# Will this change to a Trainium2 kernel pass its check?

The kernel runs 4 model parts in a row (aimv2, gmlpb, mamba370, rnnt) on the 8 cores of one Trainium2 chip. It is written with Tile and Bass and kept as a source tree under src/, which a build step joins into one file. The check builds it, runs it in the instruction-level simulator with the race detector on, and compares the outputs with a reference. The source before the change passes.

## The change

~~~diff
--- a/src/common/norms.py
+++ b/src/common/norms.py
@@ -1,9 +1,9 @@
 from src.common.dims import ACT
-def rstd(k, out, var, ready=()):
+def rstd(k, out, var, ready=(), scale=1.0):
     nc, act = k.nc, k.act
     for lane, count in ready:
         lane.hold(nc.scalar, count)
-    act(nc.scalar.activation(out, var, ACT.Ln, bias=k["eps"][0:out.shape[0], :]))
+    act(nc.scalar.activation(out, var, ACT.Ln, bias=k["eps"][0:out.shape[0], :], scale=scale))
     act.hold(nc.scalar)
     return act(nc.scalar.activation(out, out, ACT.Exp, scale=-0.5))
 def moments(k, out, room, pieces):
--- a/src/common/outputs.py
+++ b/src/common/outputs.py
@@ -16,11 +16,14 @@
     out = [k.nc.dram_tensor(name, [rows, cols], BF16) for name, rows, cols, _ in sets]
     exchange.to_first(k, *[(g[:], [(place(g[:]), src) for place, src in parts]) for g, (*_, parts) in zip(out, sets)])
     return out
-def store(k, out, g, pieces=1):
+def store(k, out, g, pieces=1, by=16):
     n = g.shape[0] // pieces
     with k.tc.If(k.core == 0):
         for i in range(pieces):
-            k.nc.sync.dma_start(out=out[n * i:n * i + n, :], in_=g[n * i:n * i + n, :])
+            to, fro = out[n * i:n * i + n, :], g[n * i:n * i + n, :]
+            if by:
+                to, fro = (t.rearrange("(a b) f -> b a f", b=by) for t in (to, fro))
+            k.nc.sync.dma_start(out=to, in_=fro)
 def run(k, after):
     outs = k.outs
     with k.tc.issue_after(after.ins):
@@ -32,5 +35,5 @@
     store(k, outs[0][768:1280, :], rest)
     store(k, outs[2], y2, 2)
     y3, = gather(k, ("y3_all", 480, 512, _halves(k["y3"])))
-    store(k, outs[3], y3)
+    store(k, outs[3], y3, by=None)
 
--- a/src/gmlpb/dense_out.py
+++ b/src/gmlpb/dense_out.py
@@ -1,7 +1,7 @@
 from src.common.dims import ABC, ALU
 from src.common.pe import warm
 from src.common.section import finished, section
-from src.mamba370.own import norm_in
+from src.mamba370.own import norm_in, turned
 from src.mamba370.weights import tap_diagonals
 def dense_out(k):
     nc, pe, dve = k.nc, k.pe, k.dve
@@ -25,7 +25,9 @@
         c = dve(nc.vector.tensor_tensor(y[:], k.bank[5][0:ABC, :], k["y0_0"][:, 0:512], ALU.add))
         finished(k, "y1", (dve, c))
         warm(k, k.bank[4], 8)
+        added = c
         finished(k, "send4", (dve, norm_in(k, c, k.bank[6])))
+        turned(k, added, k.bank[0])
         tap_diagonals(k)
         warm(k, k.bank[4], 10)
 
--- a/src/mamba370/own.py
+++ b/src/mamba370/own.py
@@ -1,5 +1,5 @@
-from src.common.dims import AB, ACT, ALU
-from src.common.pe import flip, flip_out
+from src.common.dims import AB, ACT, ALU, BF16
+from src.common.pe import flip, flip_out, mm
 from src.common.norms import rstd
 from src.common.section import finished
 from src.common.vectors import column
@@ -21,31 +21,54 @@
         gained.append(k.dve(nc.vector.tensor_tensor(k["mg"][:, f], m[:], g[:, f].unsqueeze(2).to_broadcast([128, 8, AB]), ALU.mult)))
         squared.append(k.act(nc.scalar.activation(k["sq"][:, f], m[:], ACT.Square)))
     return gained, squared
+def turned(k, ready, bank):
+    k.dve.hold(k.nc.tensor, ready)
+    view, c = flip(k, bank, k["y1"][0:AB, :], AB, 4)
+    k.pe.hold(k.nc.scalar, c)
+    return k.act(k.nc.scalar.copy(k["y1T"][:], view))
 def sums(k, squared, bank):
-    nc, pe, st = k.nc, k.pe, k["mstats"]
+    nc, pe = k.nc, k.pe
     k.act.hold(nc.tensor, squared)
     for q in range(16):
-        last = nc.tensor.matmul(bank[0:AB, 0:1], k["sq"][:, q // 8, q % 8, :], k["ones"][:, 0:1], start=q == 0, stop=q == 15)
+        last = nc.tensor.matmul(bank[:, 0:AB], k["ones"][:], k["sq"][:, q // 8, q % 8, :], start=q == 0, stop=q == 15)
     c = pe(last)
     finished(k, "sq", (k.act, squared), (pe, c))
-    pe.hold(nc.vector, c)
-    c = k.dve(nc.vector.tensor_scalar(st[0:AB, 4:5], bank[0:AB, 0:1], 1 / INNER, None, ALU.mult))
-    return rstd(k, st[0:AB, 5:6], st[0:AB, 4:5], [(k.dve, c)])
-def w_out(k, n, gained, scale, bank):
+    return rstd(k, k["mrs"][:], bank[:, 0:AB], [(pe, c)], 1 / INNER)
+def _pair(bank):
+    return bank[:, 0:2 * AB].rearrange("p (t a) -> p t a", t=2)
+def w_out(k, n, gained, banks):
     nc, pe = k.nc, k.pe
-    for q in range(16):
-        if q % 8 == 0:
-            k.dve.hold(nc.tensor, gained[q // 8])
+    for f in range(2):
+        for t in range(4):
+            k.dve.hold(nc.tensor, gained[f])
             k.stream.ready(nc.tensor, f"mwo{n}0", f"mwo{n}1")
-        tile = 2 * (q % 8) + q // 8
-        last = nc.tensor.matmul(bank[0:AB, :], k["mg"][:, q // 8, q % 8, :], k[f"mwo{n}{tile // 8}"][:, tile % 8, :], start=q == 0, stop=q == 15)
-        if q == 15:
-            c = pe(last)
-            for h in range(2):
-                k.stream.release(f"mwo{n}{h}", pe, c)
-            pe.hold(nc.vector, c)
-            scale()
-            c = k.dve(nc.vector.scalar_tensor_tensor(k["y2"][:, 512 * n:512 * n + 512], bank[0:AB, :], k["mstats"][0:AB, 5:6], k["y1"][0:AB, :], ALU.mult, ALU.add))
-            finished(k, "y2", (k.dve, c))
-        yield
+            for c in range(8):
+                tile = 2 * c + f
+                w = k[f"mwo{n}{tile // 8}"][:, tile % 8, 128 * t:128 * t + 128]
+                last = mm(k, _pair(banks[t // 2])[:, t % 2], w, k["mg"][:, f, c, :], f == t % 2 == c == 0, f == 1 and c == 7)
+            if f:
+                pe(last)
+            yield
+    for h in range(2):
+        k.stream.release(f"mwo{n}{h}", pe, pe.n)
+def add(k, n, scale, banks, count):
+    nc, dve, done = k.nc, k.dve, []
+    rs = k["mrs"][:].unsqueeze(1).to_broadcast([128, 2, AB])
+    k.act.hold(nc.vector, scale)
+    for h in range(2):
+        part, tiles = k["mpart"][:, 2 * h:2 * h + 2], slice(2 * h, 2 * h + 2)
+        k.pe.hold(nc.vector, count - 2 + 2 * h)
+        dve(nc.vector.tensor_tensor(part, _pair(banks[h]), rs, ALU.mult))
+        dve.hold(nc.vector)
+        done.append(dve(nc.vector.tensor_tensor(k[f"y2T{n}"][:, tiles], part, k["y1T"][:, tiles], ALU.add)))
+    return done
+def rows(k, n, ready, bank):
+    k.dve.hold(k.nc.tensor, ready)
+    ps = bank[:].bitcast(BF16)
+    for t in range(4):
+        last = k.nc.tensor.transpose(ps[0:AB, 128 * t:128 * t + 128], k[f"y2T{n}"][:, t, :], k["ident"][:])
+    return k.pe(last)
+def rows_out(k, n, count, bank):
+    k.pe.hold(k.nc.vector, count)
+    finished(k, "y2", (k.dve, k.dve(k.nc.vector.tensor_copy(k["y2"][:, 512 * n:512 * n + 512], bank[:].bitcast(BF16)[0:AB, 0:512]))))
 
--- a/src/mamba370/plan.py
+++ b/src/mamba370/plan.py
@@ -38,5 +38,9 @@
     "mg": (W + 24576, [128, 2, CORES, AB], BF16),
     "sq": (W + 26624, [128, 2, CORES, AB], BF16),
     "y2": (W + 22528, [AB, DIM], BF16),
+    "y1T": (W + 19712, [128, 4, AB], BF16),
+    "mrs": (W + 28672, [128, AB], F32),
+    "mpart": (W + 28928, [128, 4, AB], F32),
+    **{f"y2T{n}": (W + 29952 + 512 * n, [128, 4, AB], BF16) for n in range(2)},
 }
 
--- a/src/rnnt/drive.py
+++ b/src/rnnt/drive.py
@@ -1,19 +1,17 @@
 from src.common.dims import A, ALU
-from src.common.pe import flip, flip_out, mm
+from src.common.pe import mm
 from src.common.vectors import column
 GATES = (("r", 0, 3), ("n", 2, 5), ("z", 1, 7))
 def drive(k, ready):
-    nc, pe, dve, xT = k.nc, k.pe, k.dve, k["rxT"]
-    dve.hold(nc.tensor, ready)
-    view, c = flip(k, k.bank[2], k["y2"][0:A, 0:512], A, 4)
-    dve.hold(nc.tensor, flip_out(k, xT[:], view, c))
+    nc, pe, dve, xT = k.nc, k.pe, k.dve, k["y2T0"]
     k.stream.ready(nc.tensor, "rin0", "rin1")
     bias, done = column(k, "rnnt_b_in", 12), {}
     for name, gate, bank in GATES:
         out = k.bank[bank][:, 0:4 * A].rearrange("p (t a) -> p t a", t=4)
         for t in range(4):
             for kt in range(4):
-                last = mm(k, out[:, t], k[f"rin{kt // 2}"][:, kt % 2, gate, 128 * t:128 * t + 128], xT[:, kt, :], kt == 0, kt == 3)
+                dve.hold(nc.tensor, ready[kt // 2])
+                last = mm(k, out[:, t], k[f"rin{kt // 2}"][:, kt % 2, gate, 128 * t:128 * t + 128], xT[:, kt, 0:A], kt == 0, kt == 3)
         pe.hold(nc.vector, pe(last))
         done[name] = dve(nc.vector.tensor_tensor(k[f"drive_{name}"][:], out, bias[:, 4 * gate:4 * gate + 4].unsqueeze(2).to_broadcast([128, 4, A]), ALU.add))
     for h in range(2):
--- a/src/rnnt/last.py
+++ b/src/rnnt/last.py
@@ -15,27 +15,38 @@
         k.dve.hold(nc.gpsimd, gained[1])
         padded = k.pool(nc.gpsimd.memset(k["trC"][:], 0.0))
         state = loop.first(k, k.bank[5])
-        first = Feed(own.w_out(k, 0, gained, lambda: k.act.hold(nc.vector, scale), k.bank[2]))
-        first.take(8)
+        first = Feed(own.w_out(k, 0, gained, (k.bank[2], k.bank[7])))
+        first.take(4)
         scale = own.sums(k, squared[1], k.bank[1])
         nc.scalar.preload_act_table_set(SIGMOID)
         first.drain()
-        ready = k.dve.n
+        ready = own.add(k, 0, scale, (k.bank[2], k.bank[7]), k.pe.n)
         loop.early(k, state)
         driven = drive(k, ready)
         k.pool.hold(nc.vector, padded)
-        half = []
-        rest = Feed(own.w_out(k, 1, gained, lambda: None, k.bank[3]))
+        rest = Feed(own.w_out(k, 1, gained, (k.bank[3], k.bank[7])))
+        at = {}
         def between(i):
+            if i == 0:
+                at["rows0"] = own.rows(k, 0, ready[1], k.bank[2])
+            rest.take(2)
+            if i == 4:
+                at["sums"] = k.pe.n
+            if i == 6:
+                at["rows1"] = own.rows(k, 1, at["added"], k.bank[5])
             if i == 7:
-                half.append(residual(k, 0, k.dve.n))
-            else:
-                rest.take(2)
+                at["half"] = residual(k, 0, k.dve.n)
         def after(i):
-            if i == 8:
-                statistics(k, 0, half[0])
+            if i == 0:
+                own.rows_out(k, 0, at["rows0"], k.bank[2])
             if i == 1:
                 rest_out(k, k.bank[0])
+            if i == 5:
+                at["added"] = own.add(k, 1, scale, (k.bank[3], k.bank[7]), at["sums"])[1]
+            if i == 6:
+                own.rows_out(k, 1, at["rows1"], k.bank[5])
+            if i == 8:
+                statistics(k, 0, at["half"])
         end = loop.loop(k, driven, between, after)
         nc.scalar.preload_act_table_set(LN_EXP)
         end = mlp(k, end)
--- a/src/rnnt/plan.py
+++ b/src/rnnt/plan.py
@@ -2,7 +2,6 @@
 from src.common.arena import WORK as W
 from src.common.dims import A, BF16, F32, SEQ
 PLAN = {
-    "rxT": (W + 41760, [128, 4, A], BF16),
     "drive_r": (W + 42272, [128, 4, A], BF16),
     "drive_z": (W + 42752, [128, 4, A], BF16),
     "drive_n": (W + 43232, [128, 4, A], F32),
~~~

## Review

The first question is where src/mamba370/plan.py places the tiles near the new y1T, mrs, mpart and y2T0/y2T1, and how large W-relative neighbours are.

~~~text
$ cat -n src/mamba370/plan.py | sed -n '1,50p'
1	from src.common.arena import EXTRA, RECV
2	from src.common.arena import WORK as W
3	from src.common.dims import AB, BF16, CORES, F32
4	from src.mamba370.config import DIM, T
5	PLAN = {
6	    "dtap": (W + 41728, [128, 16, 128], BF16),
7	    "hn": (W + 16896, [AB, 512], BF16),
8	    "mjunk": (W + 17920, [AB, 512], BF16),
9	    "send4": (W + 18944, [128, 4, AB], BF16),
10	    "mstats": (W + 64896, [128, 8], F32),
11	    "recv4": (RECV + 8704, [128, CORES, 4, AB], BF16),
12	    "mhT": (W + 20448, [128, 4, T], BF16),
13	    "pre": (W + 24544, [128, 4, 516], BF16),
14	    "u": (W + 28672, [128, 4, T], BF16),
15	    "zs": (W + 9728, [128, 2, T], BF16),
16	    **{n: (EXTRA + 64 * i, [128, 4, 4], F32) for i, n in enumerate(("xb", "ab", "da", "runp"))},
17	    "parts": (EXTRA + 256, [128, 4, 12], BF16),
18	    "run3": (W + 47872, [12, T], BF16),
19	    "th0": (W + 49920, [128, T], BF16),
20	    "th1": (W + 50944, [128, T], BF16),
21	    "runc": (W + 51968, [128, 4, 4], F32),
22	    "dtc": (W + 52032, [128, 4, 4], F32),
23	    "vd": (W + 52096, [128, 4, 4, 64], BF16),
24	    "gtd": (W + 54144, [128, 4, 128], BF16),
25	    "gto": (W + 55168, [128, 768], BF16),
26	    "fdd0": (W + 56704, [128, 4, 128], BF16),
27	    "fdo0": (W + 57728, [128, 768], BF16),
28	    "fdo1": (W + 16896, [128, 768], BF16),
29	    "fdd1": (W + 18432, [128, 4, 128], BF16),
30	    "dg": (W + 59264, [128, 4, 128], F32),
31	    **{f"ltd{i}": (W + 61312 + 1024 * i, [128, 4, 128], BF16) for i in range(2)},
32	    **{f"lto{i}": (W + (63360 if i == 0 else 8192), [128, 768], BF16) for i in range(2)},
33	    "mix": (W + 6144, [128, T], F32),
34	    "send5_0": (EXTRA + 6144, [128, CORES, AB], BF16),
35	    "send5_1": (EXTRA + 7168, [128, CORES, AB], BF16),
36	    "recv5_0": (RECV + 12800, [128, CORES, AB], BF16),
37	    "recv5_1": (RECV + 13824, [128, CORES, AB], BF16),
38	    "mg": (W + 24576, [128, 2, CORES, AB], BF16),
39	    "sq": (W + 26624, [128, 2, CORES, AB], BF16),
40	    "y2": (W + 22528, [AB, DIM], BF16),
41	}
~~~

src/mamba370/plan.py puts send4 at W+18944, mhT at W+20448, pre at W+24544, u at W+28672, fdd1 at W+18432 and mg at W+24576. Which tiles of the other plans lie at W+19712 to W+20448 or W+28672 to W+31000, and what are A, AB and ABC?

~~~text
$ grep -rnE '\(W \+ ?(1[5-9]|2|3[01])[0-9]{3}|\(W \+ [^0-9]|\(W,|^(A|AB|ABC|B|C|SEQ|CORES)\b.*=|A, *B|WORK|RECV =|EXTRA =' src
src/aimv2/config.py:8:CLASSES = [(0, 0, 480, "send1a", 0, 8, 0, A), (0, 480, 32, "send1a", 0, 8, A, B), (1, 0, 256, "send1a", 0, 8, AB, C),
src/aimv2/plan.py:3:from src.common.arena import WORK as W
src/aimv2/plan.py:7:    "hT": (W, [128, 8, T], BF16),
src/aimv2/plan.py:8:    "wqkv": (W + 20480, [128, 8, 3, 128], BF16),
src/aimv2/plan.py:9:    "qT": (W + 26624, [128, T], BF16),
src/aimv2/plan.py:10:    "kT": (W + 29184, [128, T], BF16),
src/aimv2/plan.py:11:    "v": (W + 31744, [128, 10, 132], BF16),
src/aimv2/plan.py:30:    "x1_0": (W, [ABC, DIM], F32),
src/aimv2/plan.py:37:    "stats2": (W + 15424, [128, 16], F32),
src/common/arena.py:6:RECV = 6 * KB
src/common/arena.py:7:WORK = 22 * KB
src/common/arena.py:11:EXTRA = RING + SLOT * SLOTS
src/common/dims.py:4:CORES = 8
src/common/dims.py:7:A, B, C, D = 60, 4, 32, 64
src/common/dims.py:8:AB, ABC, OWN = A + B, A + B + C, A + B + C + D
src/common/exchange.py:3:CORES = [list(range(8))]
src/gmlpb/plan.py:2:from src.common.arena import WORK as W
src/gmlpb/plan.py:8:    "y1": (W + 15552, [ABC, DIM], BF16),
src/gmlpb/plan.py:9:    "wposT": (W + 20480, [ABC, CORES, T], BF16),
src/mamba370/plan.py:2:from src.common.arena import WORK as W
src/mamba370/plan.py:7:    "hn": (W + 16896, [AB, 512], BF16),
src/mamba370/plan.py:8:    "mjunk": (W + 17920, [AB, 512], BF16),
src/mamba370/plan.py:9:    "send4": (W + 18944, [128, 4, AB], BF16),
src/mamba370/plan.py:12:    "mhT": (W + 20448, [128, 4, T], BF16),
src/mamba370/plan.py:13:    "pre": (W + 24544, [128, 4, 516], BF16),
src/mamba370/plan.py:14:    "u": (W + 28672, [128, 4, T], BF16),
src/mamba370/plan.py:28:    "fdo1": (W + 16896, [128, 768], BF16),
src/mamba370/plan.py:29:    "fdd1": (W + 18432, [128, 4, 128], BF16),
src/mamba370/plan.py:32:    **{f"lto{i}": (W + (63360 if i == 0 else 8192), [128, 768], BF16) for i in range(2)},
src/mamba370/plan.py:38:    "mg": (W + 24576, [128, 2, CORES, AB], BF16),
src/mamba370/plan.py:39:    "sq": (W + 26624, [128, 2, CORES, AB], BF16),
src/mamba370/plan.py:40:    "y2": (W + 22528, [AB, DIM], BF16),
src/rnnt/plan.py:2:from src.common.arena import WORK as W
src/rnnt/plan.py:3:from src.common.dims import A, BF16, F32, SEQ
~~~

How does src/rnnt/last.py order w_out, sums, drive, the loop and the banks around them?

~~~text
$ cat -n src/rnnt/last.py | sed -n '1,60p'
1	from src.aimv2.down import rest_out
2	from src.common.dims import LN_EXP, SIGMOID
3	from src.common.pe import Feed
4	from src.common.section import behind, finished, section
5	from src.mamba370 import own
6	from src.rnnt import loop
7	from src.rnnt.drive import drive
8	from src.rnnt.mlp import mlp, residual, statistics
9	def last(k):
10	    nc = k.nc
11	    with section(k, "last"):
12	        k.stream.issue("rdn1")
13	        nc.scalar.preload_act_table_set(LN_EXP)
14	        gained, squared = own.gains_out(k)
15	        k.dve.hold(nc.gpsimd, gained[1])
16	        padded = k.pool(nc.gpsimd.memset(k["trC"][:], 0.0))
17	        state = loop.first(k, k.bank[5])
18	        first = Feed(own.w_out(k, 0, gained, lambda: k.act.hold(nc.vector, scale), k.bank[2]))
19	        first.take(8)
20	        scale = own.sums(k, squared[1], k.bank[1])
21	        nc.scalar.preload_act_table_set(SIGMOID)
22	        first.drain()
23	        ready = k.dve.n
24	        loop.early(k, state)
25	        driven = drive(k, ready)
26	        k.pool.hold(nc.vector, padded)
27	        half = []
28	        rest = Feed(own.w_out(k, 1, gained, lambda: None, k.bank[3]))
29	        def between(i):
30	            if i == 7:
31	                half.append(residual(k, 0, k.dve.n))
32	            else:
33	                rest.take(2)
34	        def after(i):
35	            if i == 8:
36	                statistics(k, 0, half[0])
37	            if i == 1:
38	                rest_out(k, k.bank[0])
39	        end = loop.loop(k, driven, between, after)
40	        nc.scalar.preload_act_table_set(LN_EXP)
41	        end = mlp(k, end)
42	        finished(k, "y3", (k.dve, end))
43	        behind(k)
~~~

src/rnnt/last.py lines 14 to 39 show the old w_out filling bank 2, sums bank 1 and the rest bank 3; the first grep gave AB as 64 and ABC as 96. Which banks does src/rnnt/loop.py write and read at each step, and which waits stand before them?

~~~text
$ cat -n src/rnnt/loop.py | sed -n '1,80p'
1	from src.common.dims import ACT, ALU, SEQ, STEPS
2	from src.common.pe import flip, mm
3	R, N, Z = 4, 1, 6
4	BACK = ((R, 1), (N, 0), (Z, 2))
5	def _sums(bank):
6	    return bank[:, 0:4 * SEQ].rearrange("p (t b) -> p t b", t=4)
7	def _slot(t, i):
8	    return t[:, :, SEQ * i:SEQ * i + SEQ]
9	def _back(k, bank, gate, state, fresh):
10	    out = _sums(k.bank[bank])
11	    for t in range(4):
12	        for kt in range(4):
13	            last = mm(k, out[:, t], k[f"rback{kt // 2}"][:, kt % 2, gate, 128 * t:128 * t + 128], state[:, kt, :], fresh and t == kt == 0, kt == 3)
14	    return k.pe(last)
15	def _drive(k, bank, name, i, start=True):
16	    return mm(k, _sums(k.bank[bank]), k["ident"][:], _slot(k[f"drive_{name}"], i), start)
17	def first(k, bank):
18	    nc, dve = k.nc, k.dve
19	    view, c = flip(k, bank, k["h0"][:], SEQ, 4)
20	    k.pe.hold(nc.vector, c)
21	    dve(nc.vector.tensor_copy(k["h0T"][:], view))
22	    return dve(nc.vector.tensor_copy(k["state0"][:], view))
23	def early(k, ready):
24	    k.dve.hold(k.nc.tensor, ready)
25	    k.stream.ready(k.nc.tensor, "rback0", "rback1")
26	    return {bank: _back(k, bank, gate, k["h0T"], True) for bank, gate in BACK if bank != N}
27	def loop(k, driven, between, after):
28	    nc, pe, act, dve = k.nc, k.pe, k.act, k.dve
29	    rg, zg, ng, rn, rn2, gap, part = (k[n] for n in ("rg", "zg", "ng", "rn", "rn2", "gap", "part"))
30	    read, moved = {}, 0
31	    for i in range(STEPS):
32	        old, new = k[f"state{i % 2}"], k[f"state{1 - i % 2}"]
33	        state = _slot(k["trC"], i - 1) if i else k["h0T"]
34	        done = {}
35	        for bank, gate in BACK:
36	            name = {R: "r", Z: "z"}.get(bank)
37	            if name and i:
38	                act.hold(nc.tensor, read[bank])
39	                _drive(k, bank, name, i)
40	            dve.hold(nc.tensor, moved)
41	            if name and not i:
42	                dve.hold(nc.tensor, driven[name])
43	                done[bank] = pe(_drive(k, bank, name, 0, False))
44	            else:
45	                done[bank] = _back(k, bank, gate, state, not name)
46	        pe.hold(nc.scalar, done[R])
47	        read[R] = act(nc.scalar.activation(rg[:], _sums(k.bank[R]), ACT.Sigmoid))
48	        act.hold(nc.vector, read[R])
49	        pe.hold(nc.vector, done[N])
50	        dve(nc.vector.tensor_tensor(rn[:], rg[:], _sums(k.bank[N]), ALU.mult))
51	        dve.hold(nc.vector)
52	        c = dve(nc.vector.tensor_tensor(rn2[:], rn[:], _slot(k["drive_n"], i), ALU.add))
53	        dve.hold(nc.scalar, c)
54	        c = act(nc.scalar.activation(ng[:], rn2[:], ACT.Tanh))
55	        pe.hold(nc.scalar, done[Z])
56	        read[Z] = act(nc.scalar.activation(zg[:], _sums(k.bank[Z]), ACT.Sigmoid))
57	        act.hold(nc.vector, c)
58	        dve(nc.vector.tensor_tensor(gap[:], old[:], ng[:], ALU.subtract))
59	        act.hold(nc.vector, read[Z])
60	        dve.hold(nc.vector)
61	        dve(nc.vector.tensor_tensor(part[:], zg[:], gap[:], ALU.mult))
62	        dve.hold(nc.vector)
63	        moved = dve(nc.vector.tensor_tensor(_slot(k["trC"], i), ng[:], part[:], ALU.add))
64	        if i + 1 < STEPS:
65	            dve(nc.vector.tensor_tensor(new[:], ng[:], part[:], ALU.add))
66	        between(i)
67	        after(i)
68	    for h in range(2):
69	        k.stream.release(f"rback{h}", pe, pe.n)
70	    return moved
~~~

How do mm, flip, flip_out, Feed and warm in src/common/pe.py count and wait on the tensor engine?

~~~text
$ cat -n src/common/pe.py | sed -n '1,70p'
1	from src.common.dims import ALU, BF16
2	def mm(k, out, lhsT, rhs, start, stop=False):
3	    return k.nc.tensor.matmul(out, lhsT, rhs, start=start, stop=stop, skip_group_check=True)
4	def flip(k, bank, src, n, tiles, width=128):
5	    step = 1024 // tiles
6	    ps = bank[:].bitcast(BF16).rearrange("p (t n) -> p t n", n=step)
7	    for t in range(tiles):
8	        last = k.nc.tensor.transpose(ps[0:width, t, 0:n], src[:, width * t:width * t + width], k["ident"][0:n, 0:n])
9	    return ps[0:width, :, 0:n], k.pe(last)
10	def flip_out(k, out, view, count, cols=None):
11	    k.pe.hold(k.nc.vector, count)
12	    if cols is None:
13	        return k.dve(k.nc.vector.tensor_copy(out, view))
14	    tiles = view.shape[1]
15	    for t in range(tiles):
16	        c = k.dve(k.nc.vector.tensor_scalar(out[:, t, :], view[:, t, :], cols[:, t:t + 1], cols[:, tiles + t:tiles + t + 1], ALU.mult, ALU.add))
17	    return c
18	class Feed:
19	    def __init__(self, *pieces):
20	        self.queue = list(pieces)
21	    def add(self, *pieces):
22	        self.queue += pieces
23	    def take(self, n=1):
24	        for i in range(n):
25	            while self.queue:
26	                try:
27	                    next(self.queue[0])
28	                    break
29	                except StopIteration:
30	                    self.queue.pop(0)
31	            else:
32	                return i
33	        return n
34	    def drain(self):
35	        while self.take():
36	            pass
37	def warm(k, bank, n, columns=512):
38	    for _ in range(n):
39	        last = k.nc.tensor.matmul(bank[:, 0:columns], k["ones"][:], k["ones"][:, 0:1].to_broadcast([128, columns]), start=True, stop=True)
40	    return k.pe(last)
~~~

loop.py lines 3 to 70 use banks 4, 1 and 6, the first add's count is taken after the four pe increments of f=1, the second add's at step 4; pe.py lines 4 to 9 show flip taking no wait of its own. Open hazards: bytes under y1T, mrs, mpart, y2T; bank 0 after turned; banks 2, 5, 7; y2 readers; rxT's removal; the output DMA. What other W or EXTRA tiles does src/aimv2/plan.py place?

~~~text
$ grep -rnE '\(W[,+ ]|\(EXTRA|\(STATS|rxT|\["y2"\]|y2T|mrs|bank\[0\]|turned' src
src/aimv2/norm.py:10:        self.k, self.freed, self.turned, self.banks = k, {}, {}, banks
src/aimv2/norm.py:26:            k.pe.hold(nc.vector, self.turned[i - XN])
src/aimv2/norm.py:32:        self.view, self.turned[i] = flip(k, self.banks[i % 2], k[f"xn{i % XN}"], 128, 8)
src/aimv2/norm.py:36:            k.pe.hold(k.nc.scalar, self.turned[i])
src/aimv2/norm.py:39:            self.drained[i] = (k.dve, flip_out(k, out, self.view, self.turned[i]))
src/aimv2/project.py:53:    view, c = flip(k, k.bank[0], h1[:], 128, 4)
src/aimv2/plan.py:7:    "hT": (W, [128, 8, T], BF16),
src/aimv2/plan.py:8:    "wqkv": (W + 20480, [128, 8, 3, 128], BF16),
src/aimv2/plan.py:9:    "qT": (W + 26624, [128, T], BF16),
src/aimv2/plan.py:10:    "kT": (W + 29184, [128, T], BF16),
src/aimv2/plan.py:11:    "v": (W + 31744, [128, 10, 132], BF16),
src/aimv2/plan.py:12:    "garows": (W + 34400, [8, 128], BF16),
src/aimv2/plan.py:13:    "ga": (W + 34400 + 256, [128, 8], F32),
src/aimv2/plan.py:14:    "stats1": (W + 34688, [128, 2, 16], F32),
src/aimv2/plan.py:15:    "junk": (W + 34816, [128, DIM], BF16),
src/aimv2/plan.py:16:    **{f"xn{i}": (W + 36864 + 2048 * i, [128, DIM], BF16) for i in range(XN)},
src/aimv2/plan.py:17:    **{f"xt{i}": (W + 45056 + 2048 * i, [128, DIM], BF16) for i in range(TILES)},
src/aimv2/plan.py:18:    **{f"pT{i}": (W + 38912 + 1024 * i, [128, 512], BF16) for i in range(PT)},
src/aimv2/plan.py:19:    "diag": (W + 47104, [128, 4, 128], BF16),
src/aimv2/plan.py:20:    "nmb0": (W + 48128, [128, 512], BF16),
src/aimv2/plan.py:21:    "nmb1": (W + 49152, [128, 512], BF16),
src/aimv2/plan.py:22:    "mixn": (W + 50176, [128, 4, 128], BF16),
src/aimv2/plan.py:24:    "send1b": (EXTRA + 6144, [128, 8, D], BF16),
src/aimv2/plan.py:30:    "x1_0": (W, [ABC, DIM], F32),
src/aimv2/plan.py:31:    "x1_1": (W + 4096, [128, 512], F32),
src/aimv2/plan.py:32:    "h2_0": (W + 6144, [ABC, DIM], BF16),
src/aimv2/plan.py:33:    "h2_1": (W + 8192, [128, 512], BF16),
src/aimv2/plan.py:34:    "h2T": (W + 9216, [128, 8, OWN], BF16),
src/aimv2/plan.py:35:    "y0_0": (W + 12352, [ABC, DIM], BF16),
src/aimv2/plan.py:36:    "y0_1": (W + 14400, [128, 512], BF16),
src/aimv2/plan.py:37:    "stats2": (W + 15424, [128, 16], F32),
src/aimv2/plan.py:38:    "hid": (W + 32768, [128, 22, OWN], BF16),
src/aimv2/plan.py:39:    "sg0": (W + 39808, [128, 3, OWN], BF16),
src/aimv2/plan.py:40:    "sg1": (W + 40768, [128, 3, OWN], BF16),
src/aimv2/plan.py:41:    "xo_0": (W + 59136, [ABC, DIM], BF16),
src/aimv2/plan.py:42:    "xo_1": (W + 61184, [128, 512], BF16),
src/aimv2/plan.py:43:    "gm_0": (W + 62208, [ABC, DIM], BF16),
src/aimv2/plan.py:44:    "gm_1": (W + 64256, [128, 512], BF16),
src/aimv2/dense.py:66:            turned = turn.copy(nc.vector, k.dve)
src/aimv2/dense.py:68:        finished(k, ["wposT", "bank0", "bank1"], turned, (k.pe, last))
(117 lines in all)
~~~

Which lines in src/mamba370 name banks by index, so that writers and readers of banks 0, 2, 5 and 7 can be paired?

~~~text
$ grep -rnE 'bank\[|banks\b' src/mamba370
src/mamba370/mix.py:4:    def __init__(self, k, banks, sums):
src/mamba370/mix.py:5:        self.k, self.banks, (self.rows, self.columns) = k, banks, sums
src/mamba370/mix.py:9:        bank = self.banks[h % 2]
src/mamba370/mix.py:12:        c = k.pe(nc.tensor.matmul(bank[:], k["heads"][:, h:h + 1].to_broadcast([12, 128]), k["run3"][:], start=True, stop=True))
src/mamba370/mix.py:23:            last = nc.vector.tensor_scalar(k["dg"][:, a, :], bank[:, 128 * a:128 * a + 128], rc[:, a, h:h + 1], 0.0, ALU.add, ALU.min)
src/mamba370/mix.py:29:            last = nc.scalar.activation(k[f"fdo{i}"][:, lo:lo + cols], bank[:, 128 * a + 128:512], ACT.Exp, bias=rc[:, a, h:h + 1])
src/mamba370/link.py:6:    ps = bank[:].bitcast(BF16)
src/mamba370/link.py:14:def links(k, ready, banks):
src/mamba370/link.py:18:    places = ((banks[0], 0), (banks[1], 0), (banks[2], 0), (banks[1], 384))
src/mamba370/link.py:23:        counts[a] = pe(nc.tensor.matmul(bank[:, at:at + T - t0], k["u"][:, 2, t0:t0 + 128], k["u"][:, 3, t0:T], start=True, stop=True))
src/mamba370/link.py:27:        last = dve(nc.vector.tensor_tensor(k["gtd"][:, a, :], bank[:, at:at + 128], k["causal"][:], ALU.mult))
src/mamba370/link.py:32:        copied = act(nc.scalar.copy(k["gto"][:, lo:lo + n], bank[:, at + 128:at + 128 + n]))
src/mamba370/project.py:14:    def __init__(self, k, banks, conv_banks):
src/mamba370/project.py:15:        self.k, self.ring, self.conv_ring, self.evac, self.turned = k, Ring(banks), Ring(conv_banks), {}, 0
src/mamba370/project.py:20:            last = k.nc.tensor.matmul(bank[0:m, :], k["wf"][:, kt, lo:lo + m], k["mhT"][:, kt, :], start=kt == 0, stop=kt == 3)
src/mamba370/project.py:27:        n = lane(copy(k["pre"][:, f, 4:516], bank[:]))
src/mamba370/project.py:35:            last = nc.tensor.matmul(bank[:], k["dtap"][:, 4 * f + j, :], k["pre"][:, f, 1 + j:513 + j], start=j == 0, stop=j == 3)
src/mamba370/project.py:45:        c = k.act(k.nc.scalar.activation(th[:], bank[:], ACT.Tanh))
src/mamba370/project.py:47:        self.last[self.turned % 2] = n = k.dve(k.nc.vector.scalar_tensor_tensor(out, th[:], 1.0, bank[:], ALU.add, ALU.mult))
src/mamba370/sequence.py:13:        p = Project(k, k.bank[1:3], k.bank[3:5])
src/mamba370/sequence.py:16:        ready = step_sizes(k, k.bank[6])
src/mamba370/sequence.py:26:        mix = Mix(k, [k.bank[5], k.bank[6]], running_sum(k, ready, k.bank[6], k.bank[0]))
src/mamba370/sequence.py:35:        got, copied = link.links(k, [(k.dve, p.u[3]), (k.act, mix.rows), *p.evac.values()], [k.bank[1], k.bank[2], k.bank[0]])
src/mamba370/sequence.py:39:        first_sums(k, 1, k.bank[7], 8)
src/mamba370/sequence.py:44:        vd = link.values(k, p.u[1], k.bank[1])
src/mamba370/sequence.py:45:        gated = p.gate(0, k.bank[2])
src/mamba370/sequence.py:46:        rest = Feed(rest_sums(k, k.bank[0], 0, 22))
src/mamba370/sequence.py:48:        mix.acc = k.bank[3:5]
src/mamba370/sequence.py:57:        p.gate(1, k.bank[2])
src/mamba370/sequence.py:71:        first_out(k, 1, k.bank[7])
src/mamba370/steps.py:10:            last = nc.tensor.matmul(bank[:, 4 * r:4 * r + 4], k["mhT"][:, kt, 128 * r:128 * r + 128], k["wf"][:, kt, DT:DT + 4], start=kt == 0, stop=kt == 3)
src/mamba370/steps.py:12:    c = dve(nc.vector.tensor_tensor(xb[:], bank[:, 0:16].rearrange("p (r h) -> p r h", r=4), wide(k["hdt"][:, 0, :]), ALU.add))
src/mamba370/steps.py:29:    nc.tensor.matmul(bank[:, 16:32], k["causalf"][:], da, start=True, stop=False, skip_group_check=True)
src/mamba370/steps.py:31:        last = nc.tensor.matmul(bank[:, 32 - 4 * r:32], k["onef"][:].to_broadcast([128, 128]), da[:, 0:4 * r], start=False, stop=r == 1, skip_group_check=True)
src/mamba370/steps.py:33:    total = bank[:, 16:32].rearrange("p (r h) -> p r h", r=4)
src/mamba370/steps.py:42:    rows = row_bank[:].bitcast(BF16)
src/mamba370/own.py:28:        last = nc.tensor.matmul(bank[0:AB, 0:1], k["sq"][:, q // 8, q % 8, :], k["ones"][:, 0:1], start=q == 0, stop=q == 15)
src/mamba370/own.py:32:    c = k.dve(nc.vector.tensor_scalar(st[0:AB, 4:5], bank[0:AB, 0:1], 1 / INNER, None, ALU.mult))
src/mamba370/own.py:41:        last = nc.tensor.matmul(bank[0:AB, :], k["mg"][:, q // 8, q % 8, :], k[f"mwo{n}{tile // 8}"][:, tile % 8, :], start=q == 0, stop=q == 15)
src/mamba370/own.py:48:            c = k.dve(nc.vector.scalar_tensor_tensor(k["y2"][:, 512 * n:512 * n + 512], bank[0:AB, :], k["mstats"][0:AB, 5:6], k["y1"][0:AB, :], ALU.mult, ALU.add))
~~~

The grep shows src/mamba370/sequence.py handing bank 7 to first_sums and first_out at lines 39 and 71, and bank 0 to running_sum, links and rest_sums at lines 26, 35 and 46. Where in src/mamba370/sequence.py do these uses of banks 0 and 7 stand?

~~~text
$ cat -n src/mamba370/sequence.py | sed -n '1,80p'
1	from src.aimv2.down import first_out, first_sums, rest_sums
2	from src.common.pe import Feed
3	from src.common.section import behind, finished, section
4	from src.mamba370 import link
5	from src.mamba370.mix import Mix
6	from src.mamba370.project import Project, in_order
7	from src.mamba370.steps import running_sum, softplus, step_sizes
8	from src.rnnt.loads import biases
9	EXP = "exp_and_others"
10	def sequence(k):
11	    nc = k.nc
12	    with section(k, "mamba_sequence"):
13	        p = Project(k, k.bank[1:3], k.bank[3:5])
14	        for lane, c in in_order(k):
15	            lane.hold(nc.tensor, c)
16	        ready = step_sizes(k, k.bank[6])
17	        k.pe.hold(nc.sync)
18	        k.stream.issue("rback0")
19	        rows = biases(k, k.io[0])
20	        k.stream.issue("mwo10")
21	        nc.scalar.preload_act_table_set(EXP)
22	        p.tile(2, nc.vector, k.dve)
23	        ready = softplus(k, ready)
24	        p.tile(3, nc.scalar, k.act)
25	        p.tile(0, nc.vector, k.dve)
26	        mix = Mix(k, [k.bank[5], k.bank[6]], running_sum(k, ready, k.bank[6], k.bank[0]))
27	        k.pool.hold(nc.tensor)
28	        p.conv(2)
29	        p.tile(1, nc.scalar, k.act)
30	        mix.spread(0)
31	        p.conv(3)
32	        mix.fade(0)
33	        mix.spread(1)
34	        p.conv(0)
35	        got, copied = link.links(k, [(k.dve, p.u[3]), (k.act, mix.rows), *p.evac.values()], [k.bank[1], k.bank[2], k.bank[0]])
36	        p.conv(1)
37	        finished(k, "pre", (k.pe, k.pe.n))
38	        mix.spread(2)
39	        first_sums(k, 1, k.bank[7], 8)
40	        mix.fade(1)
41	        mix.join(0)
42	        k.dve.hold(nc.tensor, got)
43	        k.act.hold(nc.tensor, copied)
44	        vd = link.values(k, p.u[1], k.bank[1])
45	        gated = p.gate(0, k.bank[2])
46	        rest = Feed(rest_sums(k, k.bank[0], 0, 22))
47	        rest.take(2)
48	        mix.acc = k.bank[3:5]
49	        mix.product(0, vd)
50	        mix.fade(2)
51	        mix.spread(3)
52	        mix.join(1)
53	        rest.take(2)
54	        mix.product(1, vd)
55	        mix.fade(3)
56	        k.dve.hold(nc.tensor, gated)
57	        p.gate(1, k.bank[2])
58	        k.stream.release("wf", k.pe, k.pe.n)
59	        k.stream.issue("mwo11")
60	        mix.join(2)
61	        first = mix.finish(0, nc.gpsimd, k.pool)
62	        rest.take(2)
63	        mix.product(2, vd)
64	        rest.take(2)
65	        mix.join(3)
66	        mix.product(3, vd)
67	        end = mix.finish(1, nc.vector, k.dve)
68	        finished(k, ["bo", "bmd"], (k.io[0], rows))
69	        finished(k, "send5_0", (k.pool, first))
70	        finished(k, "send5_1", (k.dve, end))
71	        first_out(k, 1, k.bank[7])
72	        behind(k)
73	        rest.drain()
74	        for n in range(2):
75	            for j in range(3):
76	                k.stream.release(f"down{n}{j}", k.pe, k.pe.n)
~~~

What do section, finished and behind in src/common/section.py do to order one section after another?

~~~text
$ cat -n src/common/section.py | sed -n '1,80p'
1	from contextlib import contextmanager
2	@contextmanager
3	def section(k, name):
4	    for lane in k.lanes:
5	        lane.restart()
6	    k.stream.restart()
7	    k.used, k.early, done = {}, {}, {}
8	    with k.tc.tile_critical(name=name, done=done):
9	        yield
10	        ends = [(lane, lane.n) for lane in k.lanes if lane.n and lane not in k.loose]
11	        for tensor_name, tensor in k.used.items():
12	            for lane, count in k.early.get(tensor_name, ends):
13	                done.setdefault((lane.sem, count), []).append(tensor[:])
14	        for lane in k.lanes:
15	            if lane.n:
16	                done.setdefault((lane.sem, lane.n), [])
17	    k.used = None
18	def finished(k, names, *at):
19	    for n in [names] if isinstance(names, str) else names:
20	        k.early[n] = at
21	def behind(k):
22	    t = k["scrap"]
23	    k.dve(k.nc.vector.memset(t[0:1, 0:1], 0.0))
24	    k.act(k.nc.scalar.copy(t[32:33, 0:1], k["eps"][32:33, :]))
25	    if k.pool.n:
26	        k.pool.hold(k.nc.gpsimd)
27	        k.pool(k.nc.gpsimd.memset(t[64:65, 0:1], 0.0))
~~~

section.py lines 10 to 15 give every used tile the ends of the lanes that have counted and are not loose, unless finished names other counts, and sequence.py uses banks 0 and 7 under those ends. y1 keeps finished at the add count though turned reads it later. Where are used, done and the tile memory handled?

~~~text
$ grep -rnE '\.used|def (hold|restart|__getitem__|__call__|ready|release|issue|place)|loose|tile_critical|alloc|k\.early|PLAN|\["y1"\]' src
src/main.py:2:from src.aimv2.plan import PLAN as AIMV2
src/main.py:3:from src.common.consts import PLAN as CONSTS
src/main.py:6:from src.common.vectors import PLAN as VECTORS
src/main.py:7:from src.gmlpb.plan import PLAN as GMLPB
src/main.py:8:from src.mamba370.plan import PLAN as MAMBA
src/main.py:9:from src.rnnt.plan import PLAN as RNNT
src/aimv2/plan.py:6:PLAN = {
src/aimv2/attention.py:88:        finished(k, list(vectors.PLAN), (vector_lane, rows))
src/aimv2/scores.py:6:        self.k, self.ring, self.copied, self.row_count, self.used = k, Ring(banks), copied, {}, {}
src/aimv2/scores.py:28:            k.pe.hold(nc.vector, self.used["diag"])
src/aimv2/scores.py:33:        self.used["diag"] = k.pe(nc.tensor.matmul(bank[:, 0:n], k["ones"][:], k["diag"][:, 0:cnt, :], start=True, stop=True))
src/aimv2/scores.py:34:        k.pe.hold(nc.scalar, self.used["diag"])
src/aimv2/scores.py:36:            k.pe.hold(nc.scalar, self.used[b - 2])
src/aimv2/attend.py:19:        self.scores.used[b] = c = k.pe(last)
src/aimv2/attend.py:49:    def place(self, b):
src/common/section.py:7:    k.used, k.early, done = {}, {}, {}
src/common/section.py:8:    with k.tc.tile_critical(name=name, done=done):
src/common/section.py:10:        ends = [(lane, lane.n) for lane in k.lanes if lane.n and lane not in k.loose]
src/common/section.py:11:        for tensor_name, tensor in k.used.items():
src/common/section.py:12:            for lane, count in k.early.get(tensor_name, ends):
src/common/section.py:17:    k.used = None
src/common/section.py:20:        k.early[n] = at
src/common/kit.py:7:    def __getitem__(self, b):
src/common/kit.py:10:        if self.k.used is not None:
src/common/kit.py:11:            self.k.used[f"bank{b}"] = self.k.arena.bank[b]
src/common/kit.py:20:        self.kept, self.used = {}, None
src/common/kit.py:25:        self.loose = set(self.io)
src/common/kit.py:26:    def place(self, name, offset, shape, dtype=BF16):
src/common/kit.py:28:        if self.used is not None:
src/common/kit.py:29:            self.used[name] = t
src/common/kit.py:31:    def __getitem__(self, name):
src/common/kit.py:34:        if self.used is not None:
src/common/kit.py:35:            self.used[name] = self.kept[name]
src/common/outputs.py:27:        y1, y0 = gather(k, ("y1_all", 768, 512, _tokens(k["y1"], ABC)), ("y0_all", 768, 1024, _tokens(k["y0_0"], ABC)))
src/common/arena.py:15:        self.slab = nc.alloc_sbuf_tensor("arena", [128, TOTAL], mybir.dt.uint8)
src/common/arena.py:17:        self.bank = [nc.alloc_psum_tensor(f"bank{b}", [128, 512], F32) for b in range(8)]
src/common/arena.py:18:    def place(self, name, offset, shape, dtype=BF16):
src/common/arena.py:19:        return self.nc.alloc_sbuf_tensor_at(name, list(shape), dtype, offset=self.base + offset)
src/common/stream.py:12:        k.loose |= set(self.lane)
src/common/stream.py:13:    def restart(self):
(56 lines in all)
~~~

The grep named kit.py lines 7 to 35 for used and arena.py line 19 for fixed placement, but did not print hold. Which lines of src/rnnt/mlp.py touch y2 and banks 2, 3, 5 and 7 after residual at step 7, and on which waits?

~~~text
$ cat -n src/rnnt/mlp.py | sed -n '1,60p'
1	from src.common.dims import ACT, ALU, BF16
2	from src.common.pe import mm, warm
3	from src.common.norms import moments, rstd
4	from src.common.vectors import column
5	HALF = 30
6	BANK = (7, 0)
7	def residual(k, h, ready):
8	    k.dve.hold(k.nc.tensor, ready)
9	    k.stream.ready(k.nc.tensor, "rwo")
10	    for kt in range(-1, 4):
11	        for j in range(4):
12	            out, cols = k.bank[BANK[h]][32 * j:32 * j + 32, 0:128], slice(128 * j, 128 * j + 128)
13	            if kt < 0:
14	                last = mm(k, out, k["ident"][0:64, HALF * h:HALF * h + 32], k["y2"][:, cols], True)
15	            else:
16	                last = mm(k, out, k["trC"][:, kt, HALF * h:HALF * h + 32], k["rwo"][:, kt, cols], False, kt == 3)
17	    return k.pe(last)
18	def statistics(k, h, count):
19	    nc, dve, x3, st = k.nc, k.dve, k["x3"], k["rstats"]
20	    k.pe.hold(nc.vector, count)
21	    c = dve(nc.vector.tensor_tensor(x3[:, h, :], k.bank[BANK[h]][:, 0:128], k["bo"][:], ALU.add))
22	    return moments(k, st[:, 2 * h:2 * h + 2], st[:, 8 + 6 * h:14 + 6 * h], [(dve, c, x3[:, h, :])])
23	def norm(k):
24	    nc, pe, act, dve, st = k.nc, k.pe, k.act, k.dve, k["rstats"]
25	    rows = st[:, 0:4].rearrange("p (h s) -> p s h", s=2)
26	    mean, spread = st[:, 4:6], st[:, 6:8]
27	    warm(k, k.bank[3], 2)
28	    dve.hold(nc.tensor)
29	    c = pe(nc.tensor.matmul(k.bank[1][:, 0:2], k["fold4"][:], rows[:, 0], start=True, stop=True))
30	    warm(k, k.bank[3], 2)
31	    pe.hold(nc.vector, c)
32	    dve(nc.vector.tensor_copy(mean, k.bank[1][:, 0:2]))
33	    dve.hold(nc.vector)
34	    dve(nc.vector.tensor_tensor(spread, rows[:, 0], mean, ALU.subtract))
35	    dve.hold(nc.vector)
36	    dve(nc.vector.tensor_tensor(spread, spread, spread, ALU.mult))
37	    dve.hold(nc.vector)
38	    dve.hold(nc.tensor, dve(nc.vector.tensor_tensor(spread, spread, rows[:, 1], ALU.add)))
39	    c = pe(nc.tensor.matmul(k.bank[1][:, 0:2], k["fold4"][:], spread, start=True, stop=True))
40	    warm(k, k.bank[3], 3)
41	    act.hold(nc.vector, rstd(k, st[:, 20:22], k.bank[1][:, 0:2], [(pe, c)]))
42	    ps = k.bank[7][:].bitcast(BF16)
43	    for h in range(2):
44	        c = dve(nc.vector.tensor_scalar(k["rhn"][:, h, :], k["x3"][:, h, :], st[:, 4 + h:5 + h], st[:, 20 + h:21 + h], ALU.subtract, ALU.mult))
45	        dve.hold(nc.tensor, c)
46	        last = nc.tensor.transpose(ps[:, 128 * h:128 * h + 128], k["rhn"][:, h, :], k["ident"][:])
47	    c = pe(last)
48	    warm(k, k.bank[3], 3)
49	    g, b = column(k, "rnnt_g_m", 4), column(k, "rnnt_b_m", 4)
50	    view = ps[:, 0:256].rearrange("p (h j t) -> p j h t", h=2, j=4)
51	    pe.hold(nc.vector, c)
52	    for j in range(4):
53	        c = dve(nc.vector.tensor_scalar(k["rhT"][:, j], view[:, j], g[:, j:j + 1], b[:, j:j + 1], ALU.mult, ALU.add))
54	    return c
55	def up(k, ready):
56	    nc, pe, act, dve, bias = k.nc, k.pe, k.act, k.dve, column(k, "rnnt_b_mup", 16)
57	    k.stream.ready(nc.tensor, "rup0", "rup1", "rdn0", "rdn1")
58	    done = []
59	    for g in range(4):
60	        bank = k.bank[2 + g]
~~~

Which banks does src/gmlpb/dense_out.py use before turned, does anything else write bank 0 there, and what does the add to y1 wait for?

~~~text
$ cat -n src/gmlpb/dense_out.py | sed -n '1,40p'
1	from src.common.dims import ABC, ALU
2	from src.common.pe import warm
3	from src.common.section import finished, section
4	from src.mamba370.own import norm_in
5	from src.mamba370.weights import tap_diagonals
6	def dense_out(k):
7	    nc, pe, dve = k.nc, k.pe, k.dve
8	    with section(k, "gmlpb_out"):
9	        prod, y = k["prod"], k["y1"]
10	        gate = k["uT"][:].rearrange("p (c q) t -> p q c t", q=2)
11	        k.stream.ready(nc.tensor, "wout0", "wout1")
12	        for q in range(2):
13	            c = dve(nc.vector.tensor_tensor(prod[:, 8 * q:8 * q + 8], k[f"recv3_{q}"][:], gate[:, q], ALU.mult))
14	            dve.hold(nc.tensor, c)
15	            for core in range(8):
16	                u = 2 * core + q
17	                nc.tensor.matmul(k.bank[5][0:ABC, :], prod[:, 8 * q + core, :], k[f"wout{u // 8}"][:, u % 8, :], start=u == 0, stop=False)
18	        dve.hold(nc.sync, c)
19	        k.stream.issue("down12")
20	        row = slice(96, 97)
21	        c = pe(nc.tensor.matmul(k.bank[5][0:ABC, :], k["ones"][row, 0:ABC], k["brow"][row, 0:512], start=False, stop=True))
22	        for h in range(2):
23	            k.stream.release(f"wout{h}", pe, c)
24	        pe.hold(nc.vector, c)
25	        c = dve(nc.vector.tensor_tensor(y[:], k.bank[5][0:ABC, :], k["y0_0"][:, 0:512], ALU.add))
26	        finished(k, "y1", (dve, c))
27	        warm(k, k.bank[4], 8)
28	        finished(k, "send4", (dve, norm_in(k, c, k.bank[6])))
29	        tap_diagonals(k)
30	        warm(k, k.bank[4], 10)
~~~

mlp.py lines 8 to 14 hold the tensor engine on the count passed by last.py before residual reads y2 and overwrites bank 7. dense_out.py uses banks 5, 4 and 6 by index, so bank 0 is free of other direct writers there. Still unread are the bodies of hold and stream.release and the rest of the gmlpb and rnnt plans.

## Verdict

1. The change turns w_out to column output, spreads it over two banks, adds a transpose of y1 in gmlpb_out, drops that of y2 in drive, and rearranges the rows in the access patterns of the output DMAs except that of y3.
2. Memory: AB is 64. send4 ends at W+19456, y1T fills 19712 to 20224, mhT starts at 20448. sq ends at 28672; mrs, mpart and y2T follow from 28672 to 30976 over u. u keeps the ends of the lanes that counted and are not loose, under section.py lines 10 to 13.
3. Bank 7: first_out ends in mamba_sequence. drive's z waits for add through ready; the loop waits for driven z before the second w_out. That w_out finishes at step 3, add follows step 5, and residual at step 7 holds k.dve.n.
4. Counts: after the first drain, count-2 is tile 1. At step 4 the loop has added counts, so the second waits are later, never early.
5. sums on bank 1: Ln precedes scale, scale precedes add and driven, which the loop awaits before bank 1.
6. rows0 uses bank 2 after ready[1]; rows1 uses bank 5 after the second add. Both y2 halves precede residual and the later finished count.
7. y1 finishes before turned reads it; no later overwrite of its bytes was seen. Bank 0 has default ends.
8. Weightiest risk: early finish of y1 and release order in stream.py, unread, hence open but likely harmless. The rearranged DMAs likely cover the same rows.

Forecast: passes.

## The check

~~~text
tile_stack_aimv2_gmlpb_mamba370_rnnt.py: 49 modules, 1979 lines
Relative error of output 0 in the simulator: 3.386e-03
Relative error of output 1 in the simulator: 5.366e-03
Relative error of output 2 in the simulator: 7.172e-03
Relative error of output 3 in the simulator: 8.438e-03
1 passed
~~~

## What the pass rests on

The check passed with four output errors below 9e-3, so the forecast of passes holds, while stream.release and hold were still unread. How does hold turn a count into a semaphore wait?

~~~text
$ grep -rnE 'def |wait|sem|self\.n\b' src/common/lanes.py
2:    def __init__(self, tc, name):
3:        self.sem, self.n, self.seen = tc.alloc_semaphore(name), 0, {}
4:    def restart(self):
5:        self.n, self.seen = 0, {}
6:    def __call__(self, inst, by=1):
7:        inst.then_inc(self.sem, by)
8:        self.n += by
9:        return self.n
10:    def dma(self, inst):
12:    def hold(self, engine, count=None):
13:        count = self.n if count is None else count
15:            engine.wait_ge(self.sem, count)
18:    def __init__(self, items):
21:    def take(self, *engines):
28:    def give(self, *credit):
~~~

Where is hold defined in src/common, and which calls wait on a semaphore?

~~~text
$ grep -rnE 'def hold|def restart|def __call__|wait_ge|wait_|then_inc|self\.n\b' src/common
src/common/stream.py:13:    def restart(self):
src/common/lanes.py:3:        self.sem, self.n, self.seen = tc.alloc_semaphore(name), 0, {}
src/common/lanes.py:4:    def restart(self):
src/common/lanes.py:5:        self.n, self.seen = 0, {}
src/common/lanes.py:6:    def __call__(self, inst, by=1):
src/common/lanes.py:7:        inst.then_inc(self.sem, by)
src/common/lanes.py:8:        self.n += by
src/common/lanes.py:9:        return self.n
src/common/lanes.py:12:    def hold(self, engine, count=None):
src/common/lanes.py:13:        count = self.n if count is None else count
src/common/lanes.py:15:            engine.wait_ge(self.sem, count)
src/common/exchange.py:12:            cc.wait_inc(sem, count, acquire=[out])
src/common/exchange.py:22:                    cc.wait_inc(sem, len(parts) * ENGINES, acquire=[buffer])
~~~

lanes.py line 15 gives hold a wait_ge on the count, and line 5 restarts a seen table; line 14 was not printed. The target is the count in add of src/mamba370/own.py. Does one count less for each bank let the vector engine read a bank whose last column tile is still accumulating?

In src/mamba370/own.py each f=1 tile of w_out raises pe once, and each bank holds two tiles. After first.drain the counts count-2 and count are the ends of tiles 1 and 3, so add reads each bank when both its tiles are complete. With one less, the waits are met by tiles 0 and 2. The scale wait reaches no further on the tensor engine than the matmuls of sums, which stand before the f=1 tiles. The vector multiply then reads bank 2 or 7 while tile 1 or 3 is still accumulating, with no order between them.

~~~diff
--- a/src/mamba370/own.py
+++ b/src/mamba370/own.py
@@ -57,7 +57,7 @@
     k.act.hold(nc.vector, scale)
     for h in range(2):
         part, tiles = k["mpart"][:, 2 * h:2 * h + 2], slice(2 * h, 2 * h + 2)
-        k.pe.hold(nc.vector, count - 2 + 2 * h)
+        k.pe.hold(nc.vector, count - 3 + 2 * h)
         dve(nc.vector.tensor_tensor(part, _pair(banks[h]), rs, ALU.mult))
         dve.hold(nc.vector)
         done.append(dve(nc.vector.tensor_tensor(k[f"y2T{n}"][:, tiles], part, k["y1T"][:, tiles], ALU.add)))
~~~

Data race: the race detector should raise RaceCondition in the simulator on bank 2 or bank 7, between a w_out matmul of the last tile in that bank and the vector multiply in add.

~~~text
tile_stack_aimv2_gmlpb_mamba370_rnnt.py: 49 modules, 1979 lines
E   concourse.bass_interp.WorkerRaceCondition: Worker process crashed during simulation: 1 (exit code 1), 2 (exit code 1), 3 (exit code 1), 4 (exit code 1), 5 (exit code 1), 6 (exit code 1), 7 (exit code 1), 8 (exit code 1)
E   Worker 1 raised bass_rust.PsumBankConflict: PSUM bank conflict (core 0): DVE READ(bank2) and the earlier PE WRITE(bank2) both use PSUM bank 2, partitions 0-31, and nothing orders them: the earlier instruction is PE instruction #1353 and engine DVE is only synchronized with PE instructions through #1345. Two engines may not access one 2048-byte PSUM bank within the same 32-partition quadrant at the same time, reads included and whether or not their bytes overlap (here partitions 0-127 on PE and 0-127 on DVE): the bank is one single-ported RAM per partition and the hardware does not arbitrate. On trn2 the NEFF runs to completion and NRT reports TRAINIUM_NC_ERROR_TYPE_PSUM_COLLISION (NRT_EXEC_COMPLETED_WITH_ERR, code 1004), a colliding read can return corrupted data and a colliding Activation or DVE write is mostly dropped; measured for every pairing of a PE write, an Activation read or write and a DVE read or write in one block, clean across quadrants and across banks. Order the two with a semaphore wait, or put them on different banks. (neuron-cc's scheduler fences such pairs, in 
E   Prior Instruction I-2883 :  PE Matmult out=[dt.float32@bank2_set+64:[[512, 128], [1, 64]]] in=[dt.bfloat16@timed_kernel/mg_2793_set+960:[[1024, 128], [1, 64]], dt.bfloat16@timed_kernel/mwo01_2399_set+3712:[[4096, 128], [1, 128]]] start_tensor_calc=False stop_tensor_calc=True tile_size=(128, 128) tile_position=(0, 0)  update:S[pe]++1 layer=timed_kernel
E   Current Instruction I-2903 : DVE TensorTensor wait:S[pe]>=182 out=[dt.float32@timed_kernel/mpart_2901_set:[[256, 128], [1, 128]]] in=[dt.float32@bank2_set:[[512, 128], [1, 128]], dt.float32@timed_kernel/mrs_2861_set:[[64, 128], [0, 2], [1, 64]]] op=AluOpType.mult  update:S[dve]++1 layer=timed_kernel
E   Prior WRITE AP: PhysicalAccessPattern(ap=[[512, 128], [1, 64]], offset=64, dtype=dt.float32, dynamic_ap_info=None, memref='bank2', memsetref='bank2_set', shape_register=None, bass_ap=None)
E   Current READ AP: PhysicalAccessPattern(ap=[[512, 128], [1, 128]], offset=0, dtype=dt.float32, dynamic_ap_info=None, memref='bank2', memsetref='bank2_set', shape_register=None, bass_ap=None)
E   Prior Instruction Traceback:
E     File "test_sim_stack_aimv2_gmlpb_mamba370_rnnt.py", line 1161, in test_tile_stack_aimv2_gmlpb_mamba370_rnnt
E       _rtest()
E     File "test_sim_stack_aimv2_gmlpb_mamba370_rnnt.py", line 867, in test_tile_stack_aimv2_gmlpb_mamba370_rnnt
E       _ret = tile_stack_aimv2_gmlpb_mamba370_rnnt_kernel(tc, ins, outs)
E     File "src/main.py:26, in tile_stack_aimv2_gmlpb_mamba370_rnnt_kernel
E       schedule__run(k)
E     File "src/schedule.py:35, in schedule__run
E       rnnt_last__last(k)
E     File "src/rnnt/last.py:22, in rnnt_last__last
E       first.drain()
E     File "src/common/pe.py:35, in drain
E       while self.take():
E     File "src/common/pe.py:27, in take
E       next(self.queue[0])
E     File "src/mamba370/own.py:48, in mamba370_own__w_out
E       last = common_pe__mm(k, mamba370_own___pair(banks[t // 2])[:, t % 2], w, k["mg"][:, f, c, :], f == t % 2 == c == 0, f == 1 and c == 7)
E     File "src/common/pe.py:3, in common_pe__mm
E       return k.nc.tensor.matmul(out, lhsT, rhs, start=start, stop=stop, skip_group_check=True)
E   Current Instruction Traceback:
E     File "test_sim_stack_aimv2_gmlpb_mamba370_rnnt.py", line 1161, in test_tile_stack_aimv2_gmlpb_mamba370_rnnt
E       _rtest()
E     File "test_sim_stack_aimv2_gmlpb_mamba370_rnnt.py", line 867, in test_tile_stack_aimv2_gmlpb_mamba370_rnnt
E       _ret = tile_stack_aimv2_gmlpb_mamba370_rnnt_kernel(tc, ins, outs)
E     File "src/main.py:26, in tile_stack_aimv2_gmlpb_mamba370_rnnt_kernel
E       schedule__run(k)
E     File "src/schedule.py:35, in schedule__run
E       rnnt_last__last(k)
E     File "src/rnnt/last.py:23, in rnnt_last__last
E       ready = mamba370_own__add(k, 0, scale, (k.bank[2], k.bank[7]), k.pe.n)
E     File "src/mamba370/own.py:61, in mamba370_own__add
E       dve(nc.vector.tensor_tensor(part, mamba370_own___pair(banks[h]), rs, common_dims__ALU.mult))
E   (The other workers' errors are in this exception's `raised`, and on stderr.)
1 failed
~~~

## Why

In src/mamba370/own.py, w_out raises the pe semaphore once per finished column tile, two tiles to a bank. In the first call of add, the vector engine waits on pe for the second tile of bank 2 before its multiply, and likewise for bank 7. The passing run agrees. With both waits lowered by one, the run stopped at bank 2: the multiply waited for pe at 182, and nothing ordered the matmul of the second tile before it. Bank 7, y1's early finish and the rearranged stores were not isolated.

The try foresaw RaceCondition; worker 1 raised PsumBankConflict, reported inside WorkerRaceCondition.

In these runs, the vector read of w_out's bank held when its pe wait covered the last matmul into that bank, and failed when it reached only an earlier one.

Read before the verdict: src/mamba370/plan.py:1-50, src/rnnt/last.py:1-60, src/rnnt/loop.py:1-80, src/common/pe.py:1-70, src/mamba370/sequence.py:1-80, src/common/section.py:1-80, src/rnnt/mlp.py:1-60, src/gmlpb/dense_out.py:1-40.
